# Will this change to a Trainium2 kernel pass its check?

The kernel runs 3 model parts in a row (ast, owsm, falcon3) on the 8 cores of one Trainium2 chip. It is written with Tile and Bass and kept as a source tree under src/, which a build step joins into one file. The check builds it, runs it in the instruction-level simulator with the race detector on, and compares the outputs with a reference. The source before the change passes.

## The change

~~~diff
--- a/src/ast/config.py
+++ b/src/ast/config.py
@@ -5,5 +5,5 @@
 EXCHANGES = ["scatter_a0A", "scatter_a0B", "a0h", "a0p", "gather_a1a", "gather_a1b", "scatter_a1A", "scatter_a1B", "a1h", "a1p", "y0"]
 MIX_BANKS = (2, 3)
 TURN_BANKS, OUT_BANKS, UP_BANKS, BIAS_BANK, ROW_BANK, WARM_BANK = (4, 5), (0, 1), (2, 3, 6, 7), 7, 3, 6
-WARM_NORM, WARM_GATHER, WARM_SCATTER, WARM_FEED = 7, (5, 9), (8, 4), 5
+WARM_NORM, WARM_GATHER, WARM_SCATTER, WARM_FEED = 7, (0, 8), (2, 6), 5
 
--- a/src/ast/feed.py
+++ b/src/ast/feed.py
@@ -10,7 +10,7 @@
     def down(k):
         w = s.stream.get(f"a{l}down{k // 4}")
         return lambda lo, n: w[:, k % 4, lo:lo + n]
-    feed = Feed(s, f"a{l}", KT, FF // 128, (UP_BANKS, OUT_BANKS), up, down, (f"a{l}up2", f"a{l}down2"), f"a{l}b_up", f"a{l}b_down")
+    feed = Feed(s, f"a{l}", KT, FF // 128, (UP_BANKS, TURN_BANKS, OUT_BANKS), up, down, (f"a{l}up2", f"a{l}down2"), f"a{l}b_up", f"a{l}b_down")
     warm.keep(s, TURN_BANKS[0], WARM_FEED)
     return feed.run(norm.feed_forward(s, l, x), ACT.Gelu_apprx_tanh, GRANTS[l][2:], meanwhile)
 
--- a/src/ast/output.py
+++ b/src/ast/output.py
@@ -7,11 +7,10 @@
     wa, wb, mixed = s.stream.get(f"a{l}oA"), s.stream.get(f"a{l}oB"), s.a["xmine"]
     total = Total(s, OUT_BANKS, D // 2)
     total.start(f"a{l}b_o", *residual(s, total.half))
-    warm.keep(s, WARM_BANK, WARM_SCATTER[0])
+    warm.keep(s, WARM_BANK, WARM_SCATTER[l])
     s.free.take(s.dve, s.act, of=["xmine"])
     s.pe.wait(attend.turn(s, arrived, 0, MIX_BANKS[0], 0, s.act))
     total.add([(mixed[:, T * g:T * g + T], lambda lo, n, g=g: wa[:, g, lo:lo + n]) for g in range(4)])
-    warm.keep(s, WARM_BANK, WARM_SCATTER[1])
     s.pe.wait(attend.turn(s, arrived, 1, MIX_BANKS[1], 4, s.dve))
     total.add([(mixed[:, T * (4 + g):T * (5 + g)], lambda lo, n, g=g: wb[:, g, lo:lo + n]) for g in range(2)], last=True)
     s.stream.done(f"a{l}oB", total.marks[1])
--- a/src/common/feed.py
+++ b/src/common/feed.py
@@ -1,9 +1,9 @@
 from src.common import hidden
 from src.common.arena import T
-from src.common.tokens import Part, Total, residual
+from src.common.tokens import Part, Product, Total, residual
 class Feed:
     def __init__(self, s, name, kt, ht, banks, up, down, used, bias_up, bias_down):
-        self.s, self.name, self.kt, self.ht, (self.up_banks, self.out_banks) = s, name, kt, ht, banks
+        self.s, self.name, self.kt, self.ht, (self.up_banks, self.product_banks, self.out_banks) = s, name, kt, ht, banks
         self.up, self.down, self.used, self.bias_down = up, down, used, bias_down
         for i, b in enumerate(self.up_banks):
             hidden.open_bank(s, b, bias_up, 128 * (ht // 2) * (i % 2), ht // 2, lambda lo: s.rows.pick(bias_up, T, lo))
@@ -27,18 +27,23 @@
         s.stream.done(self.used[0], done[-1])
         s.free.give("hmine", done[-1])
         s.table("natural_log_exp")
-        total, part = Total(s, self.out_banks, 64 * kt), Part(s, self.up_banks[:2], kt)
-        total.start(self.bias_down, *residual(s, total.half))
+        product, part, total = Product(s, self.product_banks, kt), Part(s, self.up_banks[:2], kt), Total(s, self.out_banks, 64 * kt)
+        s.pe.wait(active[0])
+        for k in range(2):
+            product.add(self.down(k), a["hidt"][:, k, :])
         for k in range(ht):
             s.pe.wait(active[2 + k // n])
             part.add(self.down(k), a["hidt"][:, ht + k, :], last=k == ht - 1)
         arrived = part.send(self.name + "p")
         s.stream.grant(grants[1], s.exchange.triggered())
-        s.pe.wait(*active[:2])
-        total.add([(a["hidt"][:, k, :], self.down(k)) for k in range(ht)])
-        s.pe.wait(arrived)
-        total.turn([a["precv"][:, m, :] for m in range(kt)])
-        s.stream.done(self.used[1], total.marks[1])
-        s.free.give("hidt", total.marks[1])
+        s.pe.wait(active[1])
+        for k in range(2, ht):
+            product.add(self.down(k), a["hidt"][:, k, :], last=k == ht - 1)
+        s.stream.done(self.used[1], product.marks[1])
+        s.free.give("hidt", product.marks[1])
+        copied = product.copy("yt")
+        total.start(self.bias_down, *residual(s, total.half))
+        total.turn("yt", copied)
+        total.turn("precv", [arrived] * kt, last=True)
         return total
 
--- a/src/common/setup.py
+++ b/src/common/setup.py
@@ -24,12 +24,11 @@
     s.pe.wait(s.ident)
     s.cols = [Columns(s, s.act, 0, ast_plan.columns(ins), ast_plan.BIAS16)]
     s.qrows = Rows(s, "qrows", s.sp, ast_plan.projection_rows(ins), zeroed)
-    s.stream.allow("a0qkv")
+    s.stream.allow("a0up2")
     s.own = Loads(s.tc, "own")
     s.own.start(nc.sync.dma_start(out=a["xhi"][0:T, 0:768], in_=ins["ast_x"][bass.ds(s.core(s.sp) * T, T), :]))
     s.residual = [a["xhi"]], s.own.all()
     s.hankel = positions.load(s)
-    s.stream.allow("a0up2")
     return landed
 def rest(s):
     ins = s.ins
@@ -37,6 +36,6 @@
     s.flip = consts.flip(s)
     s.rows = Rows(s, "rows", s.sp, ast_plan.rows(ins) + owsm_plan.rows(ins), s.pe.last())
     s.qrows.more(s.sp, owsm_plan.projection_rows(ins))
+    s.cols += [Columns(s, s.sp, 1, owsm_plan.columns(ins) + owsm_plan.taps(ins), owsm_plan.BIAS16, 16), Columns(s, s.sp, 2, owsm_plan.merge_taps(ins) + falcon_plan.columns(ins))]
     s.stream.grant(ast_config.GRANTS[0][0] - s.stream.limit / 1e6)
-    s.cols += [Columns(s, s.sp, 1, owsm_plan.columns(ins) + owsm_plan.taps(ins), owsm_plan.BIAS16, 16), Columns(s, s.sp, 2, owsm_plan.merge_taps(ins) + falcon_plan.columns(ins))]
 
--- a/src/common/tokens.py
+++ b/src/common/tokens.py
@@ -1,26 +1,32 @@
 from concourse import mybir
 from src.common.arena import T
 ALU = mybir.AluOpType
-class Part:
+class Product:
     def __init__(self, s, banks, tiles):
-        self.s, self.banks, self.half, self.fresh = s, banks, tiles // 2, True
+        self.s, self.banks, self.half, self.fresh, self.marks = s, banks, tiles // 2, [True, True], [None, None]
         s.free.take(s.pe, of=banks)
-    def add(self, weights, rhs, last=False):
-        for m in range(2 * self.half):
-            b, j = divmod(m, self.half)
-            out = self.s.a.bank(self.banks[b], self.half * T)[:, T * j:T * j + T]
-            self.mm = self.s.nc.tensor.matmul(out, weights(128 * m, 128), rhs, start=self.fresh and j == 0, stop=last, skip_group_check=True)
-        self.fresh = False
+    def add(self, weights, rhs, last=False, halves=(0, 1)):
+        for b in halves:
+            for j in range(self.half):
+                out = self.s.a.bank(self.banks[b], self.half * T)[:, T * j:T * j + T]
+                mm = self.s.nc.tensor.matmul(out, weights(128 * (self.half * b + j), 128), rhs, start=self.fresh[b], stop=last, skip_group_check=True)
+                self.fresh[b] = False
+            if last:
+                self.marks[b] = self.s.pe.step(mm)
+        return mm
+    def copy(self, name):
+        s, n, marks = self.s, self.half, []
+        s.free.take(s.dve, s.act, of=[name])
+        for b, line in enumerate((s.dve, s.act)):
+            line.wait(self.marks[b])
+            copy = s.nc.vector.tensor_copy if line is s.dve else s.nc.scalar.copy
+            marks += [line.step(copy(s.a[name][:, n * b:n * b + n, :].rearrange("p m t -> p (m t)"), s.a.bank(self.banks[b], n * T)))] * n
+            s.free.give(self.banks[b], marks[-1])
+        return marks
+class Part(Product):
     def send(self, name):
-        s, n, copied = self.s, self.half, []
-        mark = s.pe.step(self.mm)
-        s.free.take(s.dve, s.act, of=["psend"])
-        for b, line in enumerate((s.dve, s.act)):
-            line.wait(mark)
-            copy = s.nc.vector.tensor_copy if line is s.dve else s.nc.scalar.copy
-            copied.append(line.step(copy(s.a["psend"][:, n * b:n * b + n, :].rearrange("p m t -> p (m t)"), s.a.bank(self.banks[b], n * T))))
-            s.free.give(self.banks[b], copied[b])
-        got, sent = s.exchange.pair(name, s.a["precv"][:, 0:2 * n, :], s.a["psend"][:, 0:2 * n, :], copied)
+        s, n, copied = self.s, 2 * self.half, self.copy("psend")
+        got, sent = s.exchange.pair(name, s.a["precv"][:, 0:n, :], s.a["psend"][:, 0:n, :], [copied[0], copied[-1]])
         s.free.give("psend", sent)
         return got
 class Total:
@@ -47,14 +53,14 @@
             if last:
                 self.marks[b] = self.s.pe.step(mm)
         return mm
-    def turn(self, tiles, ready=None):
+    def turn(self, name, marks, last=False):
         n = self.half // 128
         for b in range(2):
             for j in range(n):
-                if ready:
-                    self.s.pe.wait(ready[n * b + j])
-                mm = self.put(b, tiles[n * b + j], self.s.a["ident"][:], 128 * j, True)
+                self.s.pe.wait(marks[n * b + j])
+                mm = self.put(b, self.s.a[name][:, n * b + j, :], self.s.a["ident"][:], 128 * j, last)
             self.marks[b] = self.s.pe.step(mm)
+        self.s.free.give(name, self.marks[1])
     def copy(self, b, name, after):
         s, c = self.s, slice(self.half * b, self.half * (b + 1))
         s.act.wait(self.marks[b], after)
--- a/src/owsm/merge.py
+++ b/src/owsm/merge.py
@@ -1,30 +1,7 @@
 from src.common.arena import T
-from src.common.tokens import Total
+from src.common.tokens import Product, Total
 from src.owsm.config import D, KT, MERGE_BANKS, MERGE_TAPS, SUM_BANKS, TOTAL_BANKS
 ORDER = (1, 0)
-class Product:
-    def __init__(self, s):
-        self.s, self.fresh = s, [True, True]
-        s.free.take(s.pe, of=SUM_BANKS)
-    def add(self, weights, rhs, tiles=range(KT), last=False):
-        for m in tiles:
-            b, j = divmod(m, 4)
-            out = self.s.a.bank(SUM_BANKS[b], 4 * T)[:, T * j:T * j + T]
-            mm = self.s.nc.tensor.matmul(out, weights[:, 128 * m:128 * m + 128], rhs, start=self.fresh[b], stop=last, skip_group_check=True)
-            self.fresh[b] = False
-        return mm
-    def finish(self, terms):
-        s, marks = self.s, []
-        s.free.take(s.dve, s.act, of=["yt"])
-        for b, line in enumerate((s.dve, s.act)):
-            for i, (weights, rhs) in enumerate(terms):
-                mm = self.add(weights, rhs, range(4 * b, 4 * b + 4), i == len(terms) - 1)
-            self.mark = s.pe.step(mm)
-            line.wait(self.mark)
-            copy = s.nc.vector.tensor_copy if line is s.dve else s.nc.scalar.copy
-            marks += [line.step(copy(s.a["yt"][:, 4 * b:4 * b + 4, :].rearrange("p m t -> p (m t)"), s.a.bank(SUM_BANKS[b], 4 * T)))] * 4
-            s.free.give(SUM_BANKS[b], marks[-1])
-        return marks
 def run(s, att, loc, kept):
     nc, a = s.nc, s.a
     ready = {0: att, 1: loc}
@@ -48,20 +25,19 @@
     total, y = Total(s, TOTAL_BANKS, D // 2), a["y_bf"]
     s.pe.wait(*kept)
     total.start("b_merge", [(y, 0, 0, 512)], [(y, 512, 0, 256), (y, 0, 256, 256)])
-    product, terms = Product(s), []
-    order = [8 * h + k for h in ORDER for k in range(8)]
-    for i, k in enumerate(order):
+    product, order = Product(s, SUM_BANKS, KT), [8 * h + k for h in ORDER for k in range(8)]
+    def add(k, **how):
+        return product.add(lambda lo, n: s.stream.get(f"merge{k // 4}")[:, k % 4, lo:lo + n], a["merged"][:, k, :], **how)
+    for i, k in enumerate(order[:12]):
         s.pe.wait(copied[k])
-        w, rhs = s.stream.get(f"merge{k // 4}")[:, k % 4], a["merged"][:, k, :]
-        if i < 12:
-            mm = product.add(w, rhs)
-            if k % 4 == 3:
-                s.stream.done(f"merge{k // 4}", s.pe.step(mm))
-        else:
-            terms.append((w, rhs))
-    marks = product.finish(terms)
-    s.stream.done(f"merge{order[-1] // 4}", product.mark)
-    total.turn([a["yt"][:, m, :] for m in range(KT)], marks)
-    s.free.give("yt", total.marks[1])
+        mm = add(k)
+        if k % 4 == 3:
+            s.stream.done(f"merge{k // 4}", s.pe.step(mm))
+    for b in range(2):
+        for k in order[12:]:
+            s.pe.wait(copied[k])
+            add(k, last=k == order[-1], halves=(b,))
+    s.stream.done(f"merge{order[-1] // 4}", product.marks[1])
+    total.turn("yt", product.copy("yt"), last=True)
     return total
 
--- a/src/owsm/mlp.py
+++ b/src/owsm/mlp.py
@@ -29,7 +29,7 @@
     def down(k):
         w = s.stream.get(f"mdown{k // 4}")
         return lambda lo, n: w[:, k % 4, lo:lo + n]
-    feed = Feed(s, "o", KT, FF // 128, (UP_BANKS, TOTAL_BANKS), up, down, ("mup1", "mdown1"), "b_mup", "b_mdown")
+    feed = Feed(s, "o", KT, FF // 128, (UP_BANKS, SUM_BANKS, TOTAL_BANKS), up, down, ("mup1", "mdown1"), "b_mup", "b_mdown")
     warm.keep(s, SUM_BANKS[0], WARM_MLP)
     return feed.run(normed(s, x), ACT.Silu, GRANTS[2:])
 
--- a/src/schedule.py
+++ b/src/schedule.py
@@ -36,20 +36,19 @@
 def ast(s):
     x = setup.begin(s)
     clean, made = [], []
-    def clear():
+    def waiting():
         clean.append(edges.clear(s))
+        s.toeplitz = positions.flip(s, s.hankel)
+        for c, bank in zip(s.cols[1:], ast_config.TURN_BANKS):
+            c.turn(s.ident, bank)
     def first():
         setup.rest(s)
     def diagonals(l):
-        for i, c in enumerate(s.cols[1:] if l == 0 else ()):
-            c.turn(s.ident, ast_config.TURN_BANKS[i])
         made.append(taps.build(s, l, ast_config.LAYERS))
-    def bias():
-        s.toeplitz = positions.flip(s, s.hankel)
     def nothing():
         pass
     for l in range(ast_config.LAYERS):
-        x = ast_layer.run(s, l, x, [bias if l else first, nothing if l else clear, lambda: diagonals(l)])
+        x = ast_layer.run(s, l, x, [nothing if l else first, nothing if l else waiting, lambda: diagonals(l)])
     return x, made[-1], clean[0]
 def run(tc, ins, outs):
     s = State(tc, ins, outs)
@@ -61,16 +60,15 @@
         s.exchange = Exchange(s, handle, names)
         pieces = ast_plan.pieces(ins) + owsm_plan.pieces(ins) + falcon_plan.pieces(ins)
         s.stream = Stream(tc, s.sp, s.pe, a.touch, pieces)
-        with section(s, "layers", [y0.done()]):
+        with section(s, "layers", [y0.done(), y1.done()]):
             x, made, clean = ast(s)
             x = owsm_layer.branches(s, *owsm_layer.attention(s, x, clean, y0), made)
             got, res = falcon_norm.send(s, x)
-        y0.store(outs[0])
-        with section(s, "falcon", [y1.done()]):
             s.stream.grant(99, got[0])
             hid = hidden.run(s, falcon_norm.gain(s, got), lambda mark: y1.send([mark]))
             y1.arrive()
             got = down.run(s, hid)
+        y0.store(outs[0])
         y1.store(outs[1])
         with section(s, "finish"):
             s.sp.wait(down.finish(s, got, res))
~~~

## Review

The change regroups the down projection into Product, Part and Total, merges the layers and falcon sections, and moves setup work. Which files lie under src?

~~~text
$ wc -l src/*
     1 src/NAME
    48 src/ast/attend.py
     8 src/ast/config.py
    15 src/ast/feed.py
   115 src/ast/first.py
    15 src/ast/layer.py
    38 src/ast/norm.py
    19 src/ast/output.py
    24 src/ast/plan.py
    87 src/ast/project.py
   206 src/build.py
    56 src/common/arena.py
   115 src/common/attention.py
    15 src/common/consts.py
    63 src/common/exchange.py
    43 src/common/feed.py
    36 src/common/fold.py
    18 src/common/hidden.py
    55 src/common/norm.py
    43 src/common/order.py
    12 src/common/section.py
    41 src/common/setup.py
    17 src/common/state.py
    63 src/common/stream.py
    75 src/common/tokens.py
    56 src/common/vectors.py
     8 src/common/warm.py
     6 src/falcon3/config.py
    49 src/falcon3/down.py
    32 src/falcon3/hidden.py
    62 src/falcon3/norm.py
     9 src/falcon3/plan.py
    11 src/main.py
    29 src/owsm/attend.py
    10 src/owsm/config.py
    38 src/owsm/edges.py
    24 src/owsm/layer.py
    30 src/owsm/local.py
    66 src/owsm/merge.py
    34 src/owsm/mlp.py
    37 src/owsm/norm.py
    17 src/owsm/output.py
    27 src/owsm/plan.py
    21 src/owsm/positions.py
    81 src/owsm/project.py
    10 src/owsm/taps.py
    48 src/owsm/unit.py
    77 src/schedule.py
  2010 total
~~~

The listing gave src/common/arena.py 56 lines, and the change gives hidt, yt, precv and psend new holders. At what offsets do the tiles and banks lie?

~~~text
$ cat -n src/common/arena.py | sed -n '1,56p'
1	from concourse import mybir
2	BF, F32 = mybir.dt.bfloat16, mybir.dt.float32
3	BASE, END = 16512, 229344
4	P, T, C = 128, 80, 8
5	def size(shape, dtype):
6	    n = 1
7	    for d in shape[1:]:
8	        n *= d
9	    return -(-n * (2 if dtype == BF else 4) // 32) * 32
10	def plan(entries, at):
11	    out = {}
12	    for name, shape, dtype in entries:
13	        out[name] = (at, shape, dtype)
14	        at += size(shape, dtype)
15	    return out, at
16	FIXED, AT = plan([
17	    ("ident", [P, P], BF), ("flip", [P, P], BF), ("cols", [P, 384], F32), ("cols16", [P, 32], BF), ("rows", [P, 1024], BF), ("qrows", [P, 640], BF),
18	    ("stats", [P, 64], F32), ("small", [P, 64], F32), ("roots", [P, 16], BF), ("rootb", [P, 2, 320], BF), ("biases", [P, 16], F32), ("xhi", [P, 1024], BF), ("xlo", [P, 1024], BF), ("y_bf", [P, 1024], BF),
19	    ("xhat", [P, 1024], BF), ("xmine", [P, 8 * T], BF), ("hmine", [P, 8, T], BF), ("yt", [P, 8, T], BF), ("hall", [P, C, 6 * T], BF), ("send", [P, 672], BF),
20	    ("hpeer", [P, 8, T], BF), ("precv", [P, 8, T], BF), ("recv", [P, 768], BF), ("vrow", [P, 192], BF), ("hidt", [P, 24, T], BF), ("spare", [P, 640], BF),
21	], BASE)
22	ATTEND, ATTEND_END = plan([
23	    ("hallk", [P, 6, C * T], BF), ("qt", [P, 2, 640], BF), ("kt", [P, 2, 640], BF), ("v", [P, 5, 192], BF), ("prob", [P, 3, 640], BF), ("probt", [P, 2, 5, P], BF),
24	], AT)
25	OWSM, OWSM_END = plan([
26	    ("hloc", [P, 8, T], BF), ("aext", [P, 8, 82], BF), ("uext", [P, 8, 86], BF), ("edge", [P, 2, 40], BF), ("edges", [P, 3, 40], BF),
27	    ("valid", [P, 96], BF), ("pick", [P, 2, 96], BF), ("gated", [P, 8, 82], BF), ("pair", [P, 16, 82], BF), ("merged", [P, 16, T], BF),
28	    ("taps", [P, 40, P], BF), ("mtaps", [P, 48, P], BF),
29	], ATTEND_END)
30	OVER = [
31	    plan([("raw", [P, 2, P], F32)], FIXED["hidt"][0]), plan([("u32", [P, 1024], F32)], FIXED["hidt"][0]), plan([("biased", [P, 2, 640], F32)], FIXED["hidt"][0]),
32	    plan([("mixn", [P, 672], BF)], FIXED["send"][0]), plan([("psend", [P, 8, T], BF)], FIXED["spare"][0]), plan([("toeplitz", [P, 2, 1152], BF)], OWSM["pair"][0]), plan([("hankel", [P, 2, 1152], BF)], OWSM["mtaps"][0] + 7680),
33	    plan([("stage", [P, 3, P], BF)], OWSM["gated"][0]), plan([("xall", [P, 5, 768], BF)], OWSM["pair"][0]), plan([("xhats", [P, 5, 768], BF)], ATTEND["v"][0]),
34	    plan([("fall", [P, 2, 384], BF), ("fres", [P, 128], BF), ("fgot", [P, C, 256], BF), ("fout", [P, C, 256], BF), ("fh", [P, 16, 96], BF), ("fsilu", [P, 2, 384], F32), ("fhid", [P, 8, 96], BF)], ATTEND["hallk"][0]),
35	    plan([("fpart", [P, 2048], BF), ("ffin", [P, 256], BF)], OWSM["taps"][0]),
36	]
37	RING = OWSM_END
38	PLAN = FIXED | ATTEND | OWSM
39	for over, _ in OVER:
40	    PLAN = PLAN | over
41	assert FIXED["hidt"][0] + size([P, 1280], F32) <= AT and OVER[-2][1] <= ATTEND_END and OVER[-1][1] <= OWSM_END
42	class Arena:
43	    def __init__(self, tc):
44	        self.nc = tc.nc
45	        self.slab = self.nc.alloc_sbuf_tensor("arena", [P, (END - self.nc.sbuf_base) // 2 - 64], BF)
46	        self.psum = self.nc.alloc_psum_tensor("banks", [P, 8, 512], F32)
47	        self.t = {name: self.nc.alloc_sbuf_tensor_at(name, shape, dtype, offset=at) for name, (at, shape, dtype) in PLAN.items()}
48	        self.touched = {}
49	    def __getitem__(self, name):
50	        return self.touch(self.t[name])
51	    def touch(self, tensor):
52	        return self.touched.setdefault(tensor.name, tensor)
53	    def bank(self, b, width, n=1):
54	        return self.psum[:, b:b + n, 0:width] if n > 1 else self.psum[:, b, 0:width]
55	    def bank_bf(self, b, width):
56	        return self.psum[:, b, 0:width // 2].bitcast(BF)
~~~

Arena line 32 puts hankel at mtaps plus 7680 and toeplitz at pair, and the change moves positions.flip to layer 0. What do flip and load wait for?

~~~text
$ cat -n src/owsm/positions.py | sed -n '1,21p'
1	import concourse.bass as bass
2	from src.common.arena import P
3	from src.common.order import Loads
4	from src.owsm.config import FLIP_BANKS
5	WIDTH, PART = 1152, 384
6	def load(s):
7	    loads = Loads(s.tc, "positions")
8	    for h in range(2):
9	        src = s.ins["owsm_pos_bias"][h:h + 1, :]
10	        loads.start(s.nc.sync.dma_start(out=s.a["hankel"][:, h, :], in_=bass.AP(tensor=src.tensor, offset=src.offset, ap=[[1, P], [1, WIDTH]])))
11	    return loads
12	def flip(s, loads):
13	    nc, a = s.nc, s.a
14	    s.pe.wait(loads.all(), s.flip)
15	    for i in range(2 * WIDTH // PART):
16	        h, at, b = i // 3, PART * (i % 3), FLIP_BANKS[i % 2]
17	        s.free.take(s.pe, of=[b])
18	        s.dve.wait(s.pe.step(nc.tensor.matmul(a.bank(b, PART), a["flip"][:], a["hankel"][:, h, at:at + PART], start=True, stop=True)))
19	        mark = s.dve.step(nc.vector.tensor_copy(a["toeplitz"][:, h, at:at + PART], a.bank(b, PART)))
20	        s.free.give(b, mark)
21	    return mark
~~~

Arena lines 32 and 33 put toeplitz and xall on the same start, pair. When, in src/ast/first.py, is xall filled and last read?

~~~text
$ cat -n src/ast/first.py | sed -n '1,80p'
1	import concourse.bass as bass
2	from concourse import mybir
3	from src.ast import project
4	from src.ast.config import BIAS_BANK, D, HALF, KT, Q
5	from src.common import norm, warm
6	from src.common.arena import C, P
7	from src.common.order import Loads
8	ALU, ACT = mybir.AluOpType, mybir.ActivationFunctionType
9	GROUPS = ((0, 1), (2, 3), (4,))
10	CORES = ((0, 3), (3, 6), (6, 8))
11	BANKS = ((6, 7), (1, 5), (6, 7))
12	ON_DVE = (2, 1, 1)
13	BLOCKS = ((192, 0, 0, 2), (320, 128, 4, 3))
14	ROOT = 10
15	def load(s):
16	    x, marks = s.ins["ast_x"][:, :].rearrange("(i p) f -> p i f", p=P), []
17	    for lo, hi in ((0, 1), (1, 3), (3, 5)):
18	        loads = Loads(s.tc, f"x{lo}")
19	        loads.start(s.nc.sync.dma_start(out=s.a["xall"][:, lo:hi], in_=x[:, lo:hi]))
20	        marks += [loads.all()] * (hi - lo)
21	    return marks
22	class First:
23	    def __init__(self, s, landed):
24	        self.s, self.nc, self.landed = s, s.nc, landed
25	        self.root, self.centred, self.turned, self.ready = {}, {}, {}, {}
26	        self.half = bass.ds((s.core(s.pe) % 2) * HALF, HALF)
27	    def col(self, at, n=1):
28	        return self.s.a["stats"][:, at:at + n]
29	    def stats(self, i):
30	        s, nc, v, act = self.s, self.nc, self.s.dve, self.s.act
31	        v.wait(self.landed[i])
32	        for h in range(2):
33	            mark = v.step(nc.vector.bn_stats(s.a["small"][:, 12 * i + 6 * h:12 * i + 6 * h + 6], s.a["xall"][:, i, 384 * h:384 * h + 384]))
34	        v.wait(mark)
35	        act.wait(v.step(nc.vector.bn_aggr(self.col(2 * i, 2), s.a["small"][:, 12 * i:12 * i + 12])))
36	        act.wait(act.step(nc.scalar.activation(self.col(ROOT + i), self.col(2 * i + 1), ACT.Ln, bias=self.col(norm.EPS))))
37	        self.root[i] = act.step(nc.scalar.activation(self.col(ROOT + i), self.col(ROOT + i), ACT.Exp, scale=-0.5))
38	    def centre(self, i):
39	        s, v = self.s, self.s.dve
40	        v.wait(self.root[i])
41	        self.centred[i] = v.step(self.nc.vector.tensor_scalar(s.a["xhats"][:, i], s.a["xall"][:, i], self.col(2 * i), self.col(ROOT + i), ALU.subtract, ALU.mult))
42	    def place(self, g, k):
43	        n = 128 * len(GROUPS[g])
44	        return BANKS[g][k // 3], self.s.a.bank_bf(BANKS[g][k // 3], 1024)[:, n * (k % 3):n * (k % 3) + n]
45	    def turn(self, g, j):
46	        s = self.s
47	        s.pe.wait(self.centred[GROUPS[g][j]])
48	        if j == 0:
49	            s.free.take(s.pe, of=BANKS[g])
50	        for k in range(KT):
51	            mm = self.nc.tensor.transpose(self.place(g, k)[1][:, 128 * j:128 * j + 128], s.a["xhats"][:, GROUPS[g][j], 128 * k:128 * k + 128], s.a["ident"][:])
52	        self.turned[g] = s.pe.step(mm)
53	    def gains(self, g, tiles=range(KT)):
54	        s, nc, t = self.s, self.nc, 128 * GROUPS[g][0]
55	        for k in tiles:
56	            (b, ps), gain, bias = self.place(g, k), s.cols[0].col("a0g_a", k), s.cols[0].col("a0b_a", k)
57	            line, out = s.dve if k // 3 >= ON_DVE[g] else s.act, s.a["hallk"][:, k, t:t + 128 * len(GROUPS[g])]
58	            line.wait(self.turned[g], s.cols[0].ready)
59	            if line is s.dve:
60	                self.ready[g, k] = line.step(nc.vector.tensor_scalar(out, ps, gain, bias, ALU.mult, ALU.add))
61	            else:
62	                self.ready[g, k] = line.step(nc.scalar.activation(out, ps, ACT.Identity, bias=bias, scale=gain))
63	            s.free.give(b, self.ready[g, k])
64	    def keys_and_queries(self, g, tiles=range(KT), blocks=BLOCKS):
65	        s, a, pe, w = self.s, self.s.a, self.s.pe, self.s.stream.get("a0qkv")
66	        t, n, (c0, c1) = 128 * GROUPS[g][0], 128 * len(GROUPS[g]), CORES[g]
67	        for k in tiles:
68	            pe.wait(self.ready[g, k])
69	            queries = a["hallk"][:, k, :].rearrange("p (c t) -> p c t", c=C)[:, c0:c1, self.half]
70	            for klo, qlo, kb, qb in blocks:
71	                if k == 0 and g != 1:
72	                    s.free.take(pe, of=[kb + g // 2, *([] if g else [qb])])
73	                out = a.bank(kb + t // 512, 512)[:, t % 512:t % 512 + n]
74	                self.nc.tensor.matmul(out, w[:, k, klo:klo + 128], a["hallk"][:, k, t:t + n], start=k == 0 and g != 1, stop=k == KT - 1, skip_group_check=True)
75	                mm = self.nc.tensor.matmul(a.bank(qb, Q)[:, HALF * c0:HALF * c1], w[:, k, qlo:qlo + 128], queries, start=k == 0 and g == 0, stop=k == KT - 1, skip_group_check=True)
76	        return pe.step(mm)
77	def run(s, landed, meanwhile):
78	    f = First(s, landed)
79	    s.pe.wait(s.zeroed)
80	    warm.keep(s, 0, 8, s.a["rows"])
~~~

The schedule hands three hooks to src/ast/layer.py, whose body has not been printed. At which stage does each hook run in each layer?

~~~text
$ cat -n src/ast/layer.py | sed -n '1,15p'
1	from src.ast import attend, feed, first, norm, output, project
2	from src.ast.config import GRANTS
3	def run(s, l, start, others):
4	    if l == 0:
5	        ready, relayed = first.run(s, start, others[0])
6	    else:
7	        got = norm.attention(s, l, start)
8	        s.stream.grant(GRANTS[l][0], s.exchange.left(f"gather_a{l}b"))
9	        others[0]()
10	        folded, biases = project.prepare(s, l)
11	        ready, relayed = project.keys_and_queries(s, l, got, folded, biases), project.relay(s, got)
12	    arrived = attend.run(s, l, ready, relayed)
13	    s.stream.grant(GRANTS[l][1], s.exchange.triggered())
14	    others[1]()
15	    return feed.run(s, l, output.run(s, l, arrived), others[2])
~~~

Hook 1 of layer 0 stands after attend.run at layer lines 12 to 14, before output.run. The section boundary before hidden.run also goes. Does hidden.run guard its banks and tiles itself?

~~~text
$ cat -n src/falcon3/hidden.py | sed -n '1,32p'
1	from concourse import mybir
2	from src.common import warm
3	from src.falcon3.config import GATE_BANKS, HID, KT, N, ORDER, UP_BANKS, WARM_BANK, WARM_GATHER
4	ALU, ACT = mybir.AluOpType, mybir.ActivationFunctionType
5	def run(s, gained, at_half):
6	    nc, a, ready = s.nc, s.a, []
7	    warm.keep(s, WARM_BANK, WARM_GATHER)
8	    s.free.take(s.pe, of=GATE_BANKS + UP_BANKS)
9	    for n, k in enumerate(ORDER):
10	        s.pe.wait(gained[k])
11	        for i in range(2):
12	            for b, name in ((GATE_BANKS[i], "gate"), (UP_BANKS[i], "up")):
13	                w = s.stream.get(f"{name}{k // 4}")
14	                for m in range(4):
15	                    f = 512 * i + 128 * m
16	                    mm = nc.tensor.matmul(a.bank(b, 4 * N)[:, N * m:N * m + N], w[:, k % 4, f:f + 128], a["fh"][:, k, :], start=n + m == 0, stop=n == KT - 1, skip_group_check=True)
17	            mark = s.pe.step(mm)
18	            if n == KT - 1:
19	                ready.append(mark)
20	        if n == KT // 2:
21	            at_half(mark)
22	        if k % 4 == 3:
23	            s.stream.done(f"up{k // 4}", mark)
24	    marks = []
25	    for i in range(2):
26	        s.act.wait(ready[i])
27	        s.dve.wait(ready[i], s.act.step(nc.scalar.activation(a["fsilu"][:, i], a.bank(GATE_BANKS[i], 4 * N), ACT.Silu)))
28	        done = s.dve.step(nc.vector.tensor_tensor(a["fhid"][:, 4 * i:4 * i + 4, :].rearrange("p m t -> p (m t)"), a["fsilu"][:, i], a.bank(UP_BANKS[i], 4 * N), ALU.mult))
29	        s.free.give(GATE_BANKS[i], done)
30	        s.free.give(UP_BANKS[i], done)
31	        marks += [done] * (HID // 2)
32	    return marks
~~~

Arena line 35 puts fpart and ffin on taps, which the layers section used. What does falcon3 down wait for before it writes them and its banks?

~~~text
$ cat -n src/falcon3/down.py | sed -n '1,49p'
1	from concourse import mybir
2	from src.common import warm
3	from src.falcon3.config import DOWN_BANKS, HID, KT, N, PIECES, SUM_BANKS, WARM_BANK, WARM_SUM, XT
4	ALU = mybir.AluOpType
5	def run(s, hid):
6	    nc, a = s.nc, s.a
7	    part = a["fpart"][:, 0:KT * N].rearrange("p (m t) -> p m t", m=KT)
8	    s.free.take(s.pe, of=DOWN_BANKS)
9	    def product(m, k):
10	        out = a.bank(DOWN_BANKS[m // 4], 4 * N)[:, N * (m % 4):N * (m % 4) + N]
11	        w = s.stream.get(f"fdown{k // 2}")[:, k % 2, 128 * m:128 * m + 128]
12	        return nc.tensor.matmul(out, w, a["fhid"][:, k, :], start=k + m % 4 == 0, stop=k == HID - 1, skip_group_check=True)
13	    for k in range(HID - 2):
14	        s.pe.wait(hid[k])
15	        for m in range(KT):
16	            product(m, k)
17	    s.pe.wait(*hid)
18	    copied, got = [], []
19	    for b in range(4):
20	        for m in range(4 * b, 4 * b + 4):
21	            for k in (HID - 2, HID - 1):
22	                mm = product(m, k)
23	        line, copy = ((s.dve, nc.vector.tensor_copy), (s.act, nc.scalar.copy))[b % 2]
24	        line.wait(s.pe.step(mm))
25	        copied.append(line.step(copy(part[:, 4 * b:4 * b + 4, :].rearrange("p m t -> p (m t)"), a.bank(DOWN_BANKS[b], 4 * N))))
26	        if b % 2:
27	            got.append(s.exchange.scatter("scatter_f" + "AB"[b // 2], received(s)[:, b // 2], part[:, XT * (b // 2):XT * (b // 2) + XT, :], "R p S t -> S p R t", copied[-2:])[0])
28	    return got
29	def received(s):
30	    return s.a["fgot"][:].rearrange("p c f -> p (c f)")[:, 0:KT * N].rearrange("p (j r t) -> p j r t", j=PIECES, r=8)
31	def finish(s, got, res):
32	    nc, a, marks = s.nc, s.a, []
33	    s.free.take(s.pe, of=SUM_BANKS)
34	    s.pe.wait(res)
35	    for b in SUM_BANKS:
36	        nc.tensor.matmul(a.bank(b, 128)[0:N], a["ident"][0:N, 0:N], a["fres"][0:N, 0:128], start=True, stop=False)
37	    out = a["fout"][0:N].rearrange("t r c -> t (r c)").rearrange("t (j r c) -> t j r c", j=PIECES, r=8)
38	    warm.keep(s, WARM_BANK, WARM_SUM)
39	    for j in range(PIECES):
40	        s.pe.wait(got[j])
41	        for r in range(8):
42	            mm = nc.tensor.matmul(a.bank(SUM_BANKS[j], 128)[0:N], received(s)[:, j, r, :], a["ident"][:], start=False, stop=r == 7)
43	        s.dve.wait(s.pe.step(mm))
44	        mine = a["ffin"][0:N, 128 * j:128 * j + 128]
45	        done = s.dve.step(nc.vector.tensor_copy(mine, a.bank(SUM_BANKS[j], 128)[0:N]))
46	        marks.append(s.exchange.post("result" + "AB"[j], lambda me: ([(out[:, j, me], mine, [0])], []), [done], 64))
47	    s.exchange.settle()
48	    s.exchange.on_zero(*marks)
49	    return s.pool.step(nc.gpsimd.nop())
~~~

Arena line 34 lays out a run of tiles from the start of hallk, with fall, fgot, fout and fh among them; fh lies past the end of hallk. What does falcon3 norm send, write and wait for around the lost boundary?

~~~text
$ cat -n src/falcon3/norm.py | sed -n '1,62p'
1	from concourse import mybir
2	from src.common import norm, warm
3	from src.common.arena import C, T
4	from src.falcon3.config import N, ORDER, PIECES, TURN_BANKS, WARM_BANK, WARM_NORM, XT
5	ALU, ACT = mybir.AluOpType, mybir.ActivationFunctionType
6	SUM = 52
7	W = XT // PIECES
8	def send(s, x):
9	    nc, a, y, act = s.nc, s.a, s.a["y_bf"][0:T], s.act
10	    s.free.take(act, of=["psend"])
11	    s.free.take(s.dve, of=["y_bf"])
12	    after, mark = [None, None], x.marks[0]
13	    for h in range(2):
14	        act.wait(x.marks[h], mark)
15	        squared = act.step(nc.scalar.activation(a["u32"][0:T, 512 * h:512 * h + 512], x.out(h), ACT.Square, accum_out=norm.col(s, SUM + 2 * h)))
16	        s.dve.wait(x.marks[1 - h], *([squared_first] if h else []))
17	        mark = after[1 - h] = s.dve.step(nc.vector.tensor_copy(y[:, 512 * (1 - h):512 * (2 - h)], x.out(1 - h)))
18	        if h == 0:
19	            squared_first = squared
20	            s.dve.wait(squared)
21	            bias = s.dve.step(nc.vector.tensor_scalar(norm.col(s, SUM + 1), norm.col(s, SUM), 1.0 / 1024, norm.col(s, norm.EPS6), ALU.mult, ALU.add))
22	    for bank, marks in zip(x.banks, (after[0], squared)):
23	        s.free.give(bank, marks)
24	    mark = squared
25	    act.wait(mark, bias)
26	    act.wait(act.step(nc.scalar.activation(norm.col(s, SUM + 3), norm.col(s, SUM + 2), ACT.Ln, bias=norm.col(s, SUM + 1), scale=1.0 / 1024)))
27	    root = act.step(nc.scalar.activation(norm.col(s, SUM + 3), norm.col(s, SUM + 3), ACT.Exp, scale=-0.5))
28	    s.dve.wait(root, *after)
29	    s.free.take(s.dve, of=["xhat"])
30	    marks = [s.dve.step(nc.vector.tensor_scalar(a["xhat"][0:T, 512 * i:512 * i + 512], y[:, 512 * i:512 * i + 512], norm.col(s, SUM + 3), None, ALU.mult)) for i in range(PIECES)]
31	    s.free.take(s.dve, s.act, of=["xmine"])
32	    warm.keep(s, WARM_BANK, WARM_NORM)
33	    got = []
34	    for i, (ps, mark) in enumerate(norm.turn(s, TURN_BANKS, XT, marks)):
35	        line, copy = ((s.dve, nc.vector.tensor_copy), (s.act, nc.scalar.copy))[i]
36	        mine = a["xmine"][:, W * T * i:W * T * i + W * T]
37	        line.wait(mark)
38	        copied = line.step(copy(mine.rearrange("p (t k) -> p t k", k=W), ps.rearrange("p k t -> p t k")))
39	        s.free.give(TURN_BANKS[i], copied)
40	        got.append(s.exchange.post("gather_f" + "AB"[i], lambda me: owners(me, lambda lo, hi, at: (a["fall"][:, i, W * at:W * (at + hi - lo)], mine[:, W * lo:W * hi]), False), [copied], 16))
41	    s.table("silu")
42	    y = a["y_bf"]
43	    return got, s.exchange.post("fres", lambda me: owners(me, lambda lo, hi, at, r: (a["fres"][at:at + hi - lo, :], y[lo:hi, 128 * r:128 * r + 128]), True), after, 16)
44	def owners(me, move, each):
45	    if me < C - 2:
46	        return [], []
47	    lo, at = (2 * T - N, 0) if me == C - 2 else (0, N - T)
48	    sides = (range(0, 4), range(4, 8))
49	    if each:
50	        return [[(*move(lo, T, at, r), [r]) for r in side] for side in sides]
51	    return [[(*move(lo, T, at), list(side))] for side in sides]
52	def gain(s, got):
53	    nc, a, marks = s.nc, s.a, {}
54	    for i, k in enumerate(ORDER):
55	        tokens = a["fall"][:, k % XT // W, :].rearrange("p (t k) -> p t k", k=W)
56	        line, out, src, g = (s.act if i % 3 == 2 else s.dve), a["fh"][:, k, :], tokens[:, :, k % W], s.cols[2].col("fg", k)
57	        line.wait(got[k % XT // W])
58	        if line is s.act:
59	            marks[k] = line.step(nc.scalar.activation(out, src, ACT.Copy, scale=g))
60	        else:
61	            marks[k] = line.step(nc.vector.tensor_scalar(out, src, g, None, ALU.mult))
62	    return marks
~~~

The change sets WARM_GATHER to 0 and 8. The callers of warm.keep seen so far pass a bank and a count, sometimes a source tile. What does warm.keep do with a count of 0, and does it take the bank?

~~~text
$ cat -n src/common/warm.py | sed -n '1,8p'
1	def keep(s, bank, n, rows=None):
2	    s.free.take(s.pe, of=[bank])
3	    if rows is None:
4	        s.pe.wait(s.qrows.ready())
5	        rows = s.a["qrows"]
6	    for _ in range(n):
7	        mm = s.nc.tensor.matmul(s.a.bank(bank, 512), rows[:, 0:128], rows[:, 0:512], start=True, stop=True)
8	    s.pe.step(mm)
~~~

warm.py lines 6 to 8 leave mm unset for a count of 0. The ast/project.py callers were not shown. Is WARM_GATHER passed there for layer 0 with count 0?

~~~text
$ cat -n src/ast/project.py | sed -n '8,87p'
8	COLUMNS = {QA: ("q", 0), QB: ("q", 128), KA: ("k", 0), KB: ("k", 128)}
9	BANKS0 = (2, 3)
10	PART = {"q": 0, "k": 192, "v": 384}
11	def biases(s, l):
12	    _, columns = fold.bias_columns(s, BANKS0[0], 0, [(f"a{l}b_{n}", lo, [], []) for n, lo in COLUMNS.values()], [s.qrows.ready()], s.act)
13	    return columns, fold.value_row(s, BANKS0[1], f"a{l}b_v", 192, [], [], s.act)[1]
14	def prepare(s, l):
15	    w = s.stream.get(f"a{l}qkv", s.pe, s.dve)
16	    norm_bias = [s.cols[0].col16(f"a{l}b_a", k) for k in range(KT)]
17	    columns = [(f"a{l}b_{n}", lo, [w[:, k, PART[n] + lo:PART[n] + lo + 128] for k in range(KT)], norm_bias) for n, lo in COLUMNS.values()]
18	    _, biases = fold.bias_columns(s, BIAS_BANK, 0, columns, [s.qrows.ready(), s.cols[0].ready])
19	    used, row = fold.value_row(s, ROW_BANK, f"a{l}b_v", 192, [w[:, k, 384:576] for k in range(KT)], norm_bias)
20	    s.pe.wait(row)
21	    return fold.gains(s, w, w, [s.cols[0].col(f"a{l}g_a", k) for k in range(KT)], [used]), biases
22	def bias(s, c, rows=slice(0, 128)):
23	    return s.a["biases"][rows, c:c + 1]
24	def keys_and_queries(s, l, got, folded, biases):
25	    nc, a, pe, w = s.nc, s.a, s.pe, s.stream.get(f"a{l}qkv")
26	    hall = a["hall"][:].rearrange("p c (k t) -> p c k t", k=KT)
27	    warm.keep(s, WARM_BANK, WARM_GATHER[l])
28	    half = bass.ds((s.core(pe) % 2) * HALF, HALF)
29	    def keys(i):
30	        return lambda k: hall[:, 4 * i:4 * i + 4, k, :]
31	    products = [(b, lo, rhs) for lo, q, (k0, k1, qb) in ((192, 0, (0, 1, 2)), (320, 128, (4, 5, 3))) for b, lo, rhs in
32	                ((k0, lo, keys(0)), (k1, lo, keys(1)), (qb, q, lambda k: hall[:, :, k, half]))]
33	    s.free.take(pe, of=[b for b, _, _ in products])
34	    pe.wait(folded)
35	    done = {}
36	    for h in range(2):
37	        pe.wait(got[h])
38	        for b, lo, rhs in products:
39	            for k in range(3 * h, 3 * h + 3):
40	                mm = nc.tensor.matmul(a.bank(b, Q), w[:, k, lo:lo + 128], rhs(k), start=k == 0, stop=k == KT - 1)
41	            if h:
42	                done[b] = pe.step(mm)
43	    return [evacuate(s, i, a.bank(4 * i, Q, 2), (done[4 * i + 1], done[2 + i]), biases) for i in range(2)]
44	def evacuate(s, block, keys, done, biases):
45	    nc, a, n, (kb, qb) = s.nc, s.a, (128, 64)[block], ((0, 2), (4, 3))[block]
46	    s.act.wait(done[0], biases)
47	    out = a["kt"][0:n, block, :].rearrange("p (i c) -> p i c", i=keys.shape[1])
48	    copied = s.act.step(nc.scalar.activation(out, keys[0:n], ACT.Identity, bias=bias(s, (KA, KB)[block], slice(0, n))))
49	    for b in (kb, kb + 1):
50	        s.free.give(b, copied)
51	    s.dve.wait(done[1], biases)
52	    for h in range(2 - block):
53	        rows = slice(64 * h, 64 * h + 64)
54	        out = a["qt"][rows, block, Q * h:Q * h + Q]
55	        mark = s.dve.step(nc.vector.tensor_scalar(out, a.bank(qb, Q)[rows], bias(s, (QA, QB)[block], rows), 0.125, ALU.add, ALU.mult))
56	    s.free.give(qb, mark)
57	    return copied, mark
58	def relay(s, got):
59	    nc, a = s.nc, s.a
60	    for h in range(2):
61	        s.pool.wait(got[h])
62	        for i in range(2):
63	            src = a["hall"][:, 4 * i:4 * i + 4].rearrange("p c (k t) -> p k c t", k=KT)[:, 3 * h:3 * h + 3]
64	            mark = s.pool.step(nc.gpsimd.tensor_copy(a["hallk"][:, 3 * h:3 * h + 3].rearrange("p k (c t) -> p k c t", c=C)[:, :, 4 * i:4 * i + 4], src))
65	    return [mark]
66	class Values:
67	    def __init__(self, s, l, relayed):
68	        self.s, self.l, self.relayed, self.marks = s, l, relayed, []
69	    def part(self, i):
70	        s, nc, a, pe = self.s, self.s.nc, self.s.a, self.s.pe
71	        b, n, w = (6, 7, 6)[i], (2, 2, 1)[i], s.stream.get(f"a{self.l}qkv")
72	        pe.wait(*self.relayed)
73	        s.free.take(pe, of=[b])
74	        for j in range(n):
75	            t, out = 128 * (2 * i + j), a.bank(b, 384)[:, 192 * j:192 * j + 192]
76	            nc.tensor.matmul(out, a["ident"][:, 0:1].broadcast_to([128, 128]), a["vrow"][:], start=True, stop=False)
77	            for k in range(KT):
78	                mm = nc.tensor.matmul(out, a["hallk"][:, k, t:t + 128], w[:, k, 384:576], start=False, stop=k == KT - 1)
79	        used = pe.step(mm)
80	        line, copy = ((s.act, nc.scalar.copy), (s.dve, nc.vector.tensor_copy), (s.act, nc.scalar.copy))[i]
81	        line.wait(used)
82	        self.marks.append(line.step(copy(a["v"][:, 2 * i:2 * i + n, :].rearrange("p j c -> p (j c)"), a.bank(b, 192 * n))))
83	        s.free.give(b, self.marks[-1])
84	        if i == 2:
85	            s.stream.done(f"a{self.l}qkv", used)
86	    def ready(self):
87	        self.s.pe.wait(*self.marks)
~~~

Product takes TURN_BANKS in the AST feed. Does feed_forward give those banks back after the last reader?

~~~text
$ cat -n src/ast/norm.py | sed -n '5,38p'
5	ALU, ACT = mybir.AluOpType, mybir.ActivationFunctionType
6	def attention(s, l, x):
7	    nc, a = s.nc, s.a
8	    root, kept = norm.rooted(s, x, "xhi")
9	    warm.keep(s, WARM_BANK, WARM_NORM)
10	    halves = norm.turn(s, TURN_BANKS, KT, norm.centre(s, [x.out(0), x.out(1)], root, kept))
11	    s.free.take(s.dve, s.act, of=["xmine"])
12	    got = []
13	    for i, (ps, mark) in enumerate(halves):
14	        c = slice(240 * i, 240 * i + 240)
15	        line, copy = ((s.dve, nc.vector.tensor_copy), (s.act, nc.scalar.copy))[i]
16	        line.wait(mark)
17	        copied = line.step(copy(a["xmine"][:, c].rearrange("p (k t) -> p k t", t=T), ps))
18	        s.free.give(TURN_BANKS[i], copied)
19	        arrival, sent = s.exchange.gather(f"gather_a{l}" + "ab"[i], a["hall"][:, :, c], a["xmine"][:, c], "R p f -> S p R f", [copied])
20	        s.free.give("xmine", sent)
21	        got.append(arrival)
22	    x.low(kept)
23	    return got
24	def feed_forward(s, l, x):
25	    nc = s.nc
26	    root, kept = norm.rooted(s, x, "xhi")
27	    s.table("gelu_apprx_tanh")
28	    halves = norm.turn(s, TURN_BANKS, KT, norm.centre(s, [x.out(0), x.out(1)], root, kept))
29	    s.free.take(s.dve, of=["hmine"])
30	    marks = []
31	    for i, (ps, mark) in enumerate(halves):
32	        s.dve.wait(mark)
33	        for k in range(3):
34	            g, b = (s.cols[0].col(f"a{l}{n}_m", 3 * i + k) for n in "gb")
35	            marks.append(s.dve.step(nc.vector.tensor_scalar(s.a["hmine"][:, 3 * i + k, :], ps[:, k, :], g, b, ALU.mult, ALU.add)))
36	        s.free.give(TURN_BANKS[i], marks[-1])
37	    x.low(kept)
38	    return marks
~~~

Product takes SUM_BANKS in the OWSM feed. Does normed give them back after its copies?

~~~text
$ cat -n src/owsm/mlp.py | sed -n '1,34p'
1	from concourse import mybir
2	from src.common import norm, warm
3	from src.common.feed import Feed
4	from src.owsm.config import FF, KT, GRANTS, SUM_BANKS, TOTAL_BANKS, UP_BANKS, WARM_MLP
5	ALU, ACT = mybir.AluOpType, mybir.ActivationFunctionType
6	def normed(s, x):
7	    nc, a = s.nc, s.a
8	    root, kept = norm.rooted(s, x, "xhi")
9	    halves = norm.turn(s, SUM_BANKS, KT, norm.centre(s, [x.out(0), x.out(1)], root, kept))
10	    s.free.take(s.dve, s.act, of=["hmine"])
11	    marks = []
12	    for i, (ps, mark) in enumerate(halves):
13	        line = (s.dve, s.act)[i]
14	        line.wait(mark)
15	        for k in range(4):
16	            out, g, b = a["hmine"][:, 4 * i + k, :], s.cols[1].col("g_m", 4 * i + k), s.cols[1].col("b_m", 4 * i + k)
17	            if i == 0:
18	                done = s.dve.step(nc.vector.tensor_scalar(out, ps[:, k, :], g, b, ALU.mult, ALU.add))
19	            else:
20	                done = s.act.step(nc.scalar.activation(out, ps[:, k, :], ACT.Identity, bias=b, scale=g))
21	            marks.append(done)
22	        s.free.give(SUM_BANKS[i], done)
23	    s.table("silu")
24	    x.low(kept)
25	    return marks
26	def run(s, x):
27	    def up(k, m):
28	        return s.stream.get(f"mup{k // 4}")[:, k % 4, 128 * m:128 * m + 128]
29	    def down(k):
30	        w = s.stream.get(f"mdown{k // 4}")
31	        return lambda lo, n: w[:, k % 4, lo:lo + n]
32	    feed = Feed(s, "o", KT, FF // 128, (UP_BANKS, TOTAL_BANKS), up, down, ("mup1", "mdown1"), "b_mup", "b_mdown")
33	    warm.keep(s, SUM_BANKS[0], WARM_MLP)
34	    return feed.run(normed(s, x), ACT.Silu, GRANTS[2:])
~~~

Project line 27 runs for layers other than 0, so the count 0 is unused. Norm lines 28 to 36 and mlp lines 9 to 22 return the Product banks. common/norm.py, common/hidden.py and Tile's own section code were not read. Does the changed kernel pass?

## Verdict

1. The change makes the feed's own half a Product, merges two sections, and moves flip and column turns to layer 0's second hook.
2. toeplitz overlays xall (arena 32, 33). The centre steps (first.py 41) are awaited by PE (47). DVE writes toeplitz after PE's flip step (positions 18), so the reads are ordered first.
3. Product banks: TURN_BANKS return at norm 36, and SUM_BANKS at mlp 22. The warm writes are on PE, ahead of Product.
4. yt overlays nothing in the arena plan; copy takes it and turn gives it after PE's last read. hidt is given after Product's last matmul, which follows Part's.
5. WARM_GATHER[0] = 0 would leave mm unset (warm 6 to 8), but layer 0 goes through first.run (layer.py 4, 5).
6. The lost section boundary weighs most. gain and down write over attention tiles and taps, but falcon norm lines 14 and 16 make ACT and DVE wait for x.marks, late PE steps, and hidden and down take their banks.
7. The hankel and column loads stay ahead of the hook.
8. Open: Tile's treatment of one section with two ends, and the extra bf16 rounding of yt, likely within tolerance. It likely passes.

Forecast: passes.

## The check

~~~text
tile_stack_ast_owsm_falcon3.py: 46 modules, 1834 lines
Relative error of output 0 in the simulator: 4.053e-03
Relative error of output 1 in the simulator: 5.184e-03
Relative error of output 2 in the simulator: 5.966e-03
1 passed
~~~

## What the pass rests on

The check passed with relative errors of 4.053e-03, 5.184e-03 and 5.966e-03. Product and Total each take banks, and Total takes its own before Product is copied. Where does lib/concourse speak of races?

~~~text
$ grep -rnE 'RaceCondition|race_detect|SemaphoreRace' lib/concourse
(library or docs, not printed)
~~~

What is the exact text and order of the Product, Part and Total lines in the changed Feed.run?

~~~text
$ cat -n src/common/feed.py | sed -n '24,49p'
24	                out = a["hidt"][:, n * len(active):n * len(active) + n, :].rearrange("p m t -> p (m t)")
25	                active.append(s.act.step(s.nc.scalar.activation(out, a.bank(b, T * n), function)))
26	                s.free.give(b, active[-1])
27	        s.stream.done(self.used[0], done[-1])
28	        s.free.give("hmine", done[-1])
29	        s.table("natural_log_exp")
30	        product, part, total = Product(s, self.product_banks, kt), Part(s, self.up_banks[:2], kt), Total(s, self.out_banks, 64 * kt)
31	        s.pe.wait(active[0])
32	        for k in range(2):
33	            product.add(self.down(k), a["hidt"][:, k, :])
34	        for k in range(ht):
35	            s.pe.wait(active[2 + k // n])
36	            part.add(self.down(k), a["hidt"][:, ht + k, :], last=k == ht - 1)
37	        arrived = part.send(self.name + "p")
38	        s.stream.grant(grants[1], s.exchange.triggered())
39	        s.pe.wait(active[1])
40	        for k in range(2, ht):
41	            product.add(self.down(k), a["hidt"][:, k, :], last=k == ht - 1)
42	        s.stream.done(self.used[1], product.marks[1])
43	        s.free.give("hidt", product.marks[1])
44	        copied = product.copy("yt")
45	        total.start(self.bias_down, *residual(s, total.half))
46	        total.turn("yt", copied)
47	        total.turn("precv", [arrived] * kt, last=True)
48	        return total
~~~

Feed.run names three bank lists that its callers hand over. What is the exact Feed line of src/ast/feed.py in the changed source?

~~~text
$ cat -n src/ast/feed.py | sed -n '1,15p'
1	from concourse import mybir
2	from src.ast import norm
3	from src.ast.config import FF, KT, GRANTS, OUT_BANKS, TURN_BANKS, UP_BANKS, WARM_FEED
4	from src.common import warm
5	from src.common.feed import Feed
6	ACT = mybir.ActivationFunctionType
7	def run(s, l, x, meanwhile):
8	    def up(k, m):
9	        return s.stream.get(f"a{l}up{k // 2}")[:, k % 2, 128 * m:128 * m + 128]
10	    def down(k):
11	        w = s.stream.get(f"a{l}down{k // 4}")
12	        return lambda lo, n: w[:, k % 4, lo:lo + n]
13	    feed = Feed(s, f"a{l}", KT, FF // 128, (UP_BANKS, TURN_BANKS, OUT_BANKS), up, down, (f"a{l}up2", f"a{l}down2"), f"a{l}b_up", f"a{l}b_down")
14	    warm.keep(s, TURN_BANKS[0], WARM_FEED)
15	    return feed.run(norm.feed_forward(s, l, x), ACT.Gelu_apprx_tanh, GRANTS[l][2:], meanwhile)
~~~

The grep pointed to lib/concourse/race_detector.pyi lines 41 to 54, which name RaceCondition, SemaphoreRace and PsumBankConflict. What do those lines say of a PSUM bank that PE writes while another engine reads it?

~~~text
$ cat -n lib/concourse/race_detector.pyi | sed -n '25,80p'
(library or docs, not printed)
~~~

race_detector.pyi lines 44 to 49 count it as a conflict when two engines use the same PSUM bank in a common 32-partition quadrant without any order between them, reads counting too and whether their bytes overlap or not. Feed.run lines 30, 44 and 45 make Total take its banks before Product.copy gives any. Does the kernel fail when Product and Total of the AST feed share banks 0 and 1?

The AST feed gives Product its own banks, TURN_BANKS 4 and 5, apart from Total's OUT_BANKS 0 and 1. Total takes its banks at Feed.run line 30, before Product.copy at line 44 gives the Product banks back, so no credit makes PE wait for the copies. With Product in OUT_BANKS, PE's bias and residual matmuls of total.start at line 45 write banks 0 and 1 while DVE and ACT copy the product from them to yt, with no order between them. The race detector should report this as a data race over PSUM.

~~~diff
--- a/src/ast/feed.py
+++ b/src/ast/feed.py
@@ -10,7 +10,7 @@
     def down(k):
         w = s.stream.get(f"a{l}down{k // 4}")
         return lambda lo, n: w[:, k % 4, lo:lo + n]
-    feed = Feed(s, f"a{l}", KT, FF // 128, (UP_BANKS, TURN_BANKS, OUT_BANKS), up, down, (f"a{l}up2", f"a{l}down2"), f"a{l}b_up", f"a{l}b_down")
+    feed = Feed(s, f"a{l}", KT, FF // 128, (UP_BANKS, OUT_BANKS, OUT_BANKS), up, down, (f"a{l}up2", f"a{l}down2"), f"a{l}b_up", f"a{l}b_down")
     warm.keep(s, TURN_BANKS[0], WARM_FEED)
     return feed.run(norm.feed_forward(s, l, x), ACT.Gelu_apprx_tanh, GRANTS[l][2:], meanwhile)
 
~~~

The build should succeed and the simulator should stop in layer 0 with a data race on PSUM, named RaceCondition or PsumBankConflict, between a PE matmul and the DVE or ACT copy of bank 0 or 1.

~~~text
tile_stack_ast_owsm_falcon3.py: 46 modules, 1834 lines
E   concourse.bass_interp.WorkerRaceCondition: Worker process crashed during simulation: 2 (exit code 1), 3 (exit code 1), 4 (exit code 1), 5 (exit code 1), 6 (exit code 1), 7 (exit code 1), 8 (exit code 1)
E   Worker 2 raised bass_rust.PsumBankConflict: PSUM bank conflict (core 1): DVE READ(banks) and the earlier PE WRITE(banks) both use PSUM bank 0, partitions 0-31, and nothing orders them: the earlier instruction is PE instruction #618 and engine DVE is only synchronized with PE instructions through #614. Two engines may not access one 2048-byte PSUM bank within the same 32-partition quadrant at the same time, reads included and whether or not their bytes overlap (here partitions 0-79 on PE and 0-127 on DVE): the bank is one single-ported RAM per partition and the hardware does not arbitrate. On trn2 the NEFF runs to completion and NRT reports TRAINIUM_NC_ERROR_TYPE_PSUM_COLLISION (NRT_EXEC_COMPLETED_WITH_ERR, code 1004), a colliding read can return corrupted data and a colliding Activation or DVE write is mostly dropped; measured for every pairing of a PE write, an Activation read or write and a DVE read or write in one block, clean across quadrants and across banks. Order the two with a semaphore wait, or put them on different banks. (neuron-cc's scheduler fences such pairs, in a p
E   Prior Instruction I-4457 :  PE Matmult out=[dt.float32@banks_set:[[4096, 80], [1, 384]]] in=[dt.bfloat16@timed_kernel/rows_98_set:[[1024, 128], [1, 384]], dt.bfloat16@timed_kernel/ident_94_set+6:[[128, 128], [0, 80]]] start_tensor_calc=True stop_tensor_calc=False tile_size=(128, 128) tile_position=(0, 0)  layer=timed_kernel
E   Current Instruction I-4454 : DVE TensorCopy wait:S[pe]>=72 out=[dt.bfloat16@timed_kernel/yt_111_set:[[640, 128], [1, 240]]] in=[dt.float32@banks_set:[[4096, 128], [1, 240]]]  update:S[dve]++1 layer=timed_kernel
E   Prior WRITE AP: PhysicalAccessPattern(ap=[[4096, 80], [1, 384]], offset=0, dtype=dt.float32, dynamic_ap_info=None, memref='banks', memsetref='banks_set', shape_register=None, bass_ap=None)
E   Current READ AP: PhysicalAccessPattern(ap=[[4096, 128], [1, 240]], offset=0, dtype=dt.float32, dynamic_ap_info=None, memref='banks', memsetref='banks_set', shape_register=None, bass_ap=None)
E   Prior Instruction Traceback:
E     File "test_sim_stack_ast_owsm_falcon3.py", line 1161, in test_tile_stack_ast_owsm_falcon3
E       _rtest()
E     File "test_sim_stack_ast_owsm_falcon3.py", line 867, in test_tile_stack_ast_owsm_falcon3
E       _ret = tile_stack_ast_owsm_falcon3_kernel(tc, ins, outs)
E     File "src/main.py:11, in tile_stack_ast_owsm_falcon3_kernel
E       schedule__run(tc, ins, outs)
E     File "src/schedule.py:64, in schedule__run
E       x, made, clean = schedule__ast(s)
E     File "src/schedule.py:51, in schedule__ast
E       x = ast_layer__run(s, l, x, [nothing if l else first, nothing if l else waiting, lambda: diagonals(l)])
E     File "src/ast/layer.py:15, in ast_layer__run
E       return ast_feed__run(s, l, ast_output__run(s, l, arrived), others[2])
E     File "src/ast/feed.py:15, in ast_feed__run
E       return feed.run(ast_norm__feed_forward(s, l, x), ast_feed__ACT.Gelu_apprx_tanh, ast_config__GRANTS[l][2:], meanwhile)
E     File "src/common/feed.py:45, in run
E       total.start(self.bias_down, *common_tokens__residual(s, total.half))
E     File "src/common/tokens.py:46, in start
E       self.put(b, s.rows.pick(bias, common_arena__T), s.rows.row(bias, self.half * b, self.half))
E     File "src/common/tokens.py:39, in put
E       mm = self.s.nc.tensor.matmul(self.out(b, lo, rhs.shape[-1]), lhsT, rhs, start=self.fresh[b], stop=last, skip_group_check=True)
E   Current Instruction Traceback:
E     File "test_sim_stack_ast_owsm_falcon3.py", line 1161, in test_tile_stack_ast_owsm_falcon3
E       _rtest()
E     File "test_sim_stack_ast_owsm_falcon3.py", line 867, in test_tile_stack_ast_owsm_falcon3
E       _ret = tile_stack_ast_owsm_falcon3_kernel(tc, ins, outs)
E     File "src/main.py:11, in tile_stack_ast_owsm_falcon3_kernel
E       schedule__run(tc, ins, outs)
E     File "src/schedule.py:64, in schedule__run
E       x, made, clean = schedule__ast(s)
E     File "src/schedule.py:51, in schedule__ast
E       x = ast_layer__run(s, l, x, [nothing if l else first, nothing if l else waiting, lambda: diagonals(l)])
E     File "src/ast/layer.py:15, in ast_layer__run
E       return ast_feed__run(s, l, ast_output__run(s, l, arrived), others[2])
...
E       copied = product.copy("yt")
E     File "src/common/tokens.py:23, in copy
E       marks += [line.step(copy(s.a[name][:, n * b:n * b + n, :].rearrange("p m t -> p (m t)"), s.a.bank(self.banks[b], n * common_arena__T)))] * n
E   (The other workers' errors are in this exception's `raised`, and on stderr.)
1 failed
~~~

## Why

The changed kernel passes. In the AST feed Product, whose sums DVE and ACT copy to yt, lies in TURN_BANKS (4, 5) and Total in OUT_BANKS (0, 1), so PE's total.start at src/common/feed.py line 45 writes no bank that product.copy at line 44 reads. With Product put in OUT_BANKS as well, worker 2 raised PsumBankConflict: the DVE copy to yt and a PE matmul of total.start both used bank 0, with nothing ordering them. The runs do not isolate the merged section, the moved hooks, the OWSM feed or the order of the credits. In these runs the AST feed held with the copied-out partial sums and Total in separate banks, and failed when they shared banks with no order between copy and matmul.

Read before the verdict: src/common/arena.py:1-56, src/owsm/positions.py:1-21, src/ast/first.py:1-80, src/ast/layer.py:1-15, src/falcon3/hidden.py:1-32, src/falcon3/down.py:1-49, src/falcon3/norm.py:1-62, src/common/warm.py:1-8, src/ast/project.py:8-87, src/ast/norm.py:5-38, src/owsm/mlp.py:1-34.
